# Will this change to a Trainium2 kernel pass its check?

The kernel runs 3 model parts in a row (pythia410, gru, glmedge) on the 8 cores of one Trainium2 chip. It is written with Tile and Bass and kept as a source tree under src/, which a build step joins into one file. The check builds it, runs it in the instruction-level simulator with the race detector on, and compares the outputs with a reference. The source before the change passes.

## The change

~~~diff
--- a/src/common/costs.py
+++ b/src/common/costs.py
@@ -1,5 +1,5 @@
 def pe(columns, times=1):
-    return times * max(0.036, columns / 2150 + 0.003)
+    return times * max(0.036, columns / 1950 + 0.001)
 def act(n):
     return 0.17 + n * 0.00083
 def dve(n):
--- a/src/common/kit.py
+++ b/src/common/kit.py
@@ -4,11 +4,11 @@
 from src.common.consts import Consts
 from src.common.exchange import Exchange
 from src.common.stream import Stream
-from src.common.weave import Weave
+from src.common.weave import Do, Weave
 class Kit:
     def __init__(self, tc, ins, outs, rows, rings):
         self.tc, self.nc, self.ins, self.outs = tc, tc.nc, ins, outs
-        self.pid = tc.nc.partition_id()
+        self.pid = None
         self.arena, self.banks = Arena(tc, rows), Banks(tc)
         self.weave = Weave({"bank": SHARED, **rings})
         self.stream, self.exchange, self.consts = Stream(self), Exchange(self), Consts(self)
@@ -17,6 +17,10 @@
         return self.arena.new(name, shape, dtype, slot if slot is None or isinstance(slot, int) else slot.index)
     def bank(self, slot, shape, dtype):
         return self.banks.new(slot, shape, dtype)
+    def find_core(self):
+        yield Do({"SP": 2.7})
+        self.pid = self.nc.sync.partition_id()
+        self.post("pid")
     def own(self, base, rows):
         return bass.ds(self.pid * rows + base, rows)
     def copy(self, engine, out, src):
--- a/src/common/stream.py
+++ b/src/common/stream.py
@@ -1,33 +1,42 @@
 from src.common import costs
 from src.common.types import BF16, P
 from src.common.weave import Do
+RING = 20
 class Stream:
     def __init__(self, kit):
-        self.kit = kit
-    def dma(self, out, src, queue="SP"):
-        {"SP": self.kit.nc.sync, "ACT": self.kit.nc.scalar}[queue].dma_start(out=out, in_=src)
+        self.kit, self.turn = kit, 0
+        self.ring = [kit.tc.alloc_semaphore(f"load{i}") for i in range(RING)]
+    def queue(self, name):
+        return {"SP": self.kit.nc.sync, "ACT": self.kit.nc.scalar}[name]
+    def store(self, out, src):
+        self.kit.nc.sync.dma_start(out=out, in_=src)
+    def load(self, pairs, queue="SP"):
+        sem = self.ring[self.turn % RING]
+        self.turn += 1
+        with self.kit.tc.tile_critical(done={(sem, 16 * len(pairs)): [tile for tile, _, _ in pairs]}):
+            for _, out, src in pairs:
+                self.queue(queue).dma_start(out=out, in_=src).then_inc(sem, 16)
     def stage(self, key, loads, until=(), queue="SP", ring=None):
-        slots, size = [], 0
-        for i, load in enumerate(loads):
-            piece = yield Do({queue: costs.ISSUE}, until=until if i == 0 else (), take=(ring,) if ring and i == 0 else ())
-            slots = slots or piece.slots
-            out, src = load(*slots)
-            self.dma(out, src, queue)
-            size += out.nbytes() if callable(out.nbytes) else out.nbytes
+        take = (ring,) if ring else ()
+        piece = yield Do({queue: costs.ISSUE * len(loads)}, until=until, take=take)
+        pairs = [load(*piece.slots) for load in loads]
+        self.load(pairs, queue)
+        size = sum(out.nbytes() if callable(out.nbytes) else out.nbytes for _, out, _ in pairs)
         yield Do({"DMA": size / costs.RATE})
         self.kit.post(key, costs.LATENCY)
     def add(self, rank, key, *loads, **how):
         self.kit.spawn(self.stage(key, loads, **how), rank)
     def wide(self, name, srcs, ktiles, cols):
         out = self.kit.new(name, [P, len(srcs), ktiles, cols], BF16)
-        return out, [lambda i=i, s=s: (out[:, i, :, :], s.rearrange("(p j) n -> p j n", j=ktiles)) for i, s in enumerate(srcs)]
+        cut = lambda s: s.rearrange("(p j) n -> p j n", j=ktiles)
+        return out, [lambda i=i, s=s: (out, out[:, i, :, :], cut(s)) for i, s in enumerate(srcs)]
     def deep(self, name, src, ktiles, cols):
         out = self.kit.new(name, [P, ktiles, cols], BF16)
-        return out, [lambda: (out[:], src.rearrange("(j p) n -> p j n", p=P))]
+        return out, [lambda: (out, out[:], src.rearrange("(j p) n -> p j n", p=P))]
     def column(self, name, src, ktiles):
         out = self.kit.new(name, [P, ktiles], BF16)
-        return out, [lambda: (out[:], src.rearrange("(p j) -> p j", j=ktiles))]
+        return out, [lambda: (out, out[:], src.rearrange("(p j) -> p j", j=ktiles))]
     def row(self, name, srcs, size):
         out = self.kit.new(name, [1, len(srcs) * size], BF16)
-        return out, [lambda i=i, s=s: (out[:, i * size : (i + 1) * size], s.unsqueeze(0)) for i, s in enumerate(srcs)]
+        return out, [lambda i=i, s=s: (out, out[:, i * size : (i + 1) * size], s.unsqueeze(0)) for i, s in enumerate(srcs)]
 
--- a/src/glmedge/loads.py
+++ b/src/glmedge/loads.py
@@ -6,7 +6,7 @@
 from src.glmedge import config as c
 def two_halves(out, i, src):
     cut = lambda h: src[h * c.HALF_WIDTH : (h + 1) * c.HALF_WIDTH, :].rearrange("(p j) n -> p j n", j=8)
-    return [lambda h=h: (out()[:, i, 8 * h : 8 * h + 8, :], cut(h)) for h in range(2)]
+    return [lambda h=h: (out(), out()[:, i, 8 * h : 8 * h + 8, :], cut(h)) for h in range(2)]
 def start(kit, rank, free):
     ins, stream, st = kit.ins, kit.stream, SimpleNamespace(tiles={})
     w = lambda n: ins["glmedge_" + n][:, :]
@@ -19,15 +19,18 @@
     wkv = lambda: tile("e_wkv", [P, 2, c.TILES, c.DIM])
     stream.add(rank, "e_wq", *two_halves(wq, 0, w("w_q")), until=free["e_wq"])
     stream.add(rank + 1, "e_wkv", *two_halves(wkv, 0, w("w_k")), *two_halves(wkv, 1, w("w_v")), until=free["e_wkv"])
-    stream.add(rank + 2, "e_v", lambda: (tile("e_v", [P, c.HALF, 2, c.DIM])[:], cache("v_past")), until=free["e_v"])
+    v = lambda: tile("e_v", [P, c.HALF, 2, c.DIM])
+    stream.add(rank + 2, "e_v", lambda: (v(), v()[:], cache("v_past")), until=free["e_v"])
     wo = w("w_o").rearrange("(q p) n -> p q n", p=P)
-    stream.add(rank + 20, "e_wo", lambda: (tile("e_wo", [P, c.HEADS, c.WIDTH])[:], wo), until=free["e_wo"])
+    o = lambda: tile("e_wo", [P, c.HEADS, c.WIDTH])
+    stream.add(rank + 20, "e_wo", lambda: (o(), o()[:], wo), until=free["e_wo"])
     st.gain = kit.new("e_gain", [P, 2, 8], BF16)
     gain = lambda h: ins["glmedge_g_a"][h * c.HALF_WIDTH : (h + 1) * c.HALF_WIDTH].rearrange("(p j) -> p j", j=8)
     st.cos, sin = (kit.new("e_turn", [c.HALF, c.TURN], BF16) for _ in range(2))
     angle = lambda n: ins["glmedge_" + n][0, :].partition_broadcast(c.HALF)
-    small = [lambda h=h: (st.gain[:, h, :], gain(h)) for h in range(2)]
-    stream.add(rank, "e_small", *small, lambda: (st.cos[:], angle("cos")), lambda: (sin[:], angle("sin")))
+    small = [lambda h=h: (st.gain, st.gain[:, h, :], gain(h)) for h in range(2)]
+    stream.add(rank, "e_small", *small, lambda: (st.cos, st.cos[:], angle("cos")), lambda: (sin, sin[:], angle("sin")))
+    pickers(kit, st, rank)
     kit.spawn(matrices(kit, st, sin), rank)
     for g in range(c.HALF // 4):
         kit.spawn(flip_keys(kit, st, g, cache("k_past"), free["e_kt"]), rank + 15)
@@ -42,25 +45,26 @@
     ones = kit.consts.ones[0 : c.PAIRS, 0 : c.HALF]
     nc.gpsimd.affine_select(st.same[:], ones, [[-c.HEADS, c.HALF]], ALU.is_ge, 0.0, base=0, channel_multiplier=1)
     nc.gpsimd.affine_select(st.same[:], st.same[:], [[c.HEADS, c.HALF]], ALU.is_ge, 0.0, base=c.HEADS - 1, channel_multiplier=-1)
-    half = kit.pid % 2
-    yield Do({"DVE": 1.5})
-    st.pick = kit.new("e_pick", [c.SEQS, c.HALF], BF16)
-    nc.vector.tensor_copy(st.pick[:], ident[0 : c.SEQS, bass.ds(half * c.HALF, c.HALF)])
-    st.pick_rows = kit.new("e_pick_rows", [c.SEQS, 2 * c.OWN], BF16)
-    for h in range(2):
-        cut = bass.ds(kit.pid * c.OWN + h * c.HALF, c.OWN)
-        nc.vector.tensor_copy(st.pick_rows[:, h * c.OWN : (h + 1) * c.OWN], ident[0 : c.SEQS, cut])
+    yield Do({"DVE": 0.5})
     n = 8 * c.OWN
     total = kit.new("e_sum_f", [n, 2 * c.OWN], F32)
     nc.vector.tensor_reduce(total[:], ident[0:n, 0:n].rearrange("p (r t) -> p t r", t=2 * c.OWN), AXIS.X, ALU.add)
     st.sum = kit.new("e_sum", [n, 2 * c.OWN], BF16)
     nc.vector.tensor_copy(st.sum[:], total[:])
     kit.post("e_matrices")
+def pickers(kit, st, rank):
+    ident = kit.consts.identity
+    st.pick = kit.new("e_pick", [c.SEQS, c.HALF], BF16)
+    st.pick_rows = kit.new("e_pick_rows", [c.SEQS, 2 * c.OWN], BF16)
+    half = lambda: (st.pick, st.pick[:], ident[0 : c.SEQS, bass.ds(kit.pid % 2 * c.HALF, c.HALF)])
+    rows = lambda h: ident[0 : c.SEQS, bass.ds(kit.pid * c.OWN + h * c.HALF, c.OWN)]
+    own = [lambda h=h: (st.pick_rows, st.pick_rows[:, h * c.OWN : (h + 1) * c.OWN], rows(h)) for h in range(2)]
+    kit.stream.add(rank, "e_pick", half, *own, until=("pid",))
 def flip_keys(kit, st, g, past, free):
     nc, held = kit.nc, []
     def load(slot):
         held.extend((kit.new("e_k", [P, 4, 2, c.DIM], BF16, slot), slot))
-        return held[0][:], past[:, 4 * g : 4 * g + 4, :, :]
+        return held[0], held[0][:], past[:, 4 * g : 4 * g + 4, :, :]
     yield from kit.stream.stage(("e_k", g), [load], until=free, ring="e_k")
     piece = yield Do({"PE": costs.pe(P, 8)}, until=(("e_k", g),), take=("bank",))
     if g == 0:
--- a/src/glmedge/output.py
+++ b/src/glmedge/output.py
@@ -43,5 +43,5 @@
         end = piece.end
     yield from kit.exchange.gather("e_final", own[:], 2, until=("e_own",))
     yield Do({"SP": costs.ISSUE}, until=("e_final",))
-    kit.stream.dma(kit.outs[2][:, :], kit.exchange.slots["e_final"][0])
+    kit.stream.store(kit.outs[2][:, :], kit.exchange.slots["e_final"][0])
 
--- a/src/gru/loads.py
+++ b/src/gru/loads.py
@@ -7,19 +7,19 @@
 def gates(kit, name, src, order):
     out = kit.new(name, [P, 3, c.TILES, P], BF16)
     cut = lambda gate: src[:, kit.own(gate * c.WIDTH, P)].rearrange("(p j) n -> p j n", j=c.TILES)
-    return out, [lambda i=i, gate=gate: (out[:, i, :, :], cut(gate)) for i, gate in enumerate(order)]
+    return out, [lambda i=i, gate=gate: (out, out[:, i, :, :], cut(gate)) for i, gate in enumerate(order)]
 def start(kit, rank):
     nc, ins, stream, st = kit.nc, kit.ins, kit.stream, SimpleNamespace(units={}, flipped={})
     w = lambda n: ins["gru_" + n][:, :]
     v = lambda n: ins["gru_" + n][:]
     st.w_in, load = gates(kit, "g_in", w("w_in"), (N, R, Z))
     st.bias = kit.new("g_bias", [1, 4 * P], BF16)
-    piece = lambda i, gate: (st.bias[:, i * P : (i + 1) * P], v("b_in")[kit.own(gate * c.WIDTH, P)].unsqueeze(0))
-    stream.add(rank, "g_in", *load, *(lambda i=i, gate=gate: piece(i, gate) for i, gate in enumerate((N, R, Z))))
+    piece = lambda i, gate: (st.bias, st.bias[:, i * P : (i + 1) * P], v("b_in")[kit.own(gate * c.WIDTH, P)].unsqueeze(0))
+    stream.add(rank, "g_in", *load, *(lambda i=i, gate=gate: piece(i, gate) for i, gate in enumerate((N, R, Z))), until=("pid",))
     st.w_back, load = gates(kit, "g_back", w("w_back"), (R, Z, N))
     h0, own = kit.new("g_h0", [c.ROWS, c.WIDTH], BF16), kit.new("g_h0_own", [c.ROWS, P], BF16)
-    stream.add(rank + 0.1, "g_h0", lambda: (h0[:], w("h0")), lambda: (own[:], w("h0")[:, kit.own(0, P)]))
-    stream.add(rank + 0.2, "g_back", *load)
+    stream.add(rank + 0.1, "g_h0", lambda: (h0, h0[:], w("h0")), lambda: (own, own[:], w("h0")[:, kit.own(0, P)]), until=("pid",))
+    stream.add(rank + 0.2, "g_back", *load, until=("pid",))
     first_state(kit, st, h0, own, rank)
     st.res, st.hat, st.own = (kit.new(n, [P, c.WIDTH], BF16) for n in ("g_res", "g_hat", "g_own"))
     st.mid = kit.new("g_mid", [P, c.WIDTH], F32)
@@ -36,7 +36,7 @@
     kit.spawn(fold.stage(kit, "g_up", st.bias_up, lambda j: st.up[:, j, :], shift, gain, raw[:], ("g_up_raw",), "POOL"), rank + 12)
     st.down, load = stream.deep("g_down", w("w_mdown"), c.HIDDEN_TILES, c.WIDTH)
     st.bias_down = kit.new("g_bias_down", [P, c.WIDTH], BF16)
-    stream.add(rank + 13, "g_down", *load, lambda: (st.bias_down[:], v("b_mdown").partition_broadcast(P)))
+    stream.add(rank + 13, "g_down", *load, lambda: (st.bias_down, st.bias_down[:], v("b_mdown").partition_broadcast(P)))
     return st
 def first_state(kit, st, h0, own, rank):
     nc = kit.nc
--- a/src/gru/tail.py
+++ b/src/gru/tail.py
@@ -9,7 +9,7 @@
     yield Do({"SP": costs.ISSUE}, until=(("stored", i),))
     at = 32 * u + step * 8
     rows = kit.outs[0][kit.own(i * P, c.OWN), :].rearrange("(i two) f -> i two f", two=2)[:, 1, :]
-    kit.stream.dma(st.res[at : at + 8, :], rows)
+    kit.stream.store(st.res[at : at + 8, :], rows)
     kit.post(("res", i), costs.LATENCY)
 def mixed(kit, st, u):
     nc, last_step = kit.nc, c.PAIR * u + 1
@@ -96,5 +96,5 @@
     kit.post(("g_total", u))
     yield from kit.exchange.gather(("g_final", u), own, c.PAIR)
     yield Do({"SP": costs.ISSUE}, until=(("g_final", u),))
-    kit.stream.dma(kit.outs[1][u * P : (u + 1) * P, :], kit.exchange.slots["g_final", u][0])
+    kit.stream.store(kit.outs[1][u * P : (u + 1) * P, :], kit.exchange.slots["g_final", u][0])
 
--- a/src/pythia410/loads.py
+++ b/src/pythia410/loads.py
@@ -41,12 +41,12 @@
 def tokens(kit, st, b, rank, queue="SP"):
     def load(slot):
         st.x[b] = kit.new("p_x", [P, c.WIDTH], BF16, slot), slot
-        return st.x[b][0][:], kit.ins["pythia410_x"][b * P : (b + 1) * P, :]
+        return st.x[b][0], st.x[b][0][:], kit.ins["pythia410_x"][b * P : (b + 1) * P, :]
     kit.stream.add(rank, ("x", b), load, queue=queue, ring="p_x")
 def turn_tables(kit, st, rank):
     nc, raw = kit.nc, [kit.new("p_turn_raw", [c.BLOCKS, P, c.TURN], BF16) for _ in range(2)]
     names = ("pythia410_cos", "pythia410_sin")
-    loads = [lambda t=t, n=n: (t[:], kit.ins[n][:, :].rearrange("(b p) n -> b p n", p=P)) for t, n in zip(raw, names)]
+    loads = [lambda t=t, n=n: (t, t[:], kit.ins[n][:, :].rearrange("(b p) n -> b p n", p=P)) for t, n in zip(raw, names)]
     kit.stream.add(rank, "p_turn_raw", *loads, queue="ACT")
     st.turn = [kit.new("p_turn", [P, c.BLOCKS, 2, c.TURN], BF16) for _ in range(2)]
     def flip():
@@ -67,7 +67,7 @@
     parts, loads = [kit.new("p_bias_part", [P, P], BF16) for _ in range(2)], []
     for part, name in zip(parts, ("b_o", "b_down")):
         src = kit.ins["pythia410_" + name][:].rearrange("(c f) -> c f", f=P)[:, None, :].to_broadcast([8, c.OWN, P])
-        loads.append(lambda part=part, src=src: (part[:], src))
+        loads.append(lambda part=part, src=src: (part, part[:], src))
     kit.stream.add(rank, "p_bias_parts", *loads)
     st.bias_sum = kit.new("p_bias_sum", [P, P], F32)
     def add():
--- a/src/pythia410/output.py
+++ b/src/pythia410/output.py
@@ -31,9 +31,9 @@
     kit.give(held)
     kit.post(("p_sent", b))
 def own_rows(kit, st, b):
-    piece = yield Do({"SP": costs.ISSUE}, take=("p_own_x",))
+    piece = yield Do({"SP": costs.ISSUE}, until=("pid",), take=("p_own_x",))
     x = kit.new("p_own_x", [P, P], BF16, piece.slots[0])
-    kit.stream.dma(x[:], kit.ins["pythia410_x"][kit.own(b * P, c.OWN), :].rearrange("i (c f) -> c i f", f=P))
+    kit.stream.load([(x, x[:], kit.ins["pythia410_x"][kit.own(b * P, c.OWN), :].rearrange("i (c f) -> c i f", f=P))])
     last = yield Do({"POOL": costs.pool(P)}, after=piece.end + costs.LATENCY, until=("p_bias_sum",), take=("p_own_xb",))
     out = kit.new("p_own_xb", [P, P], F32, last.slots[0])
     kit.nc.gpsimd.tensor_tensor(out[:], x[:], st.bias_sum[:], ALU.add)
@@ -56,7 +56,7 @@
     yield from kit.exchange.rows_of_pieces(key, own[:].rearrange_multi_partition("(c i) f -> c i f", c=8))
     kit.give(last.slots[0])
     yield Do({"SP": costs.ISSUE}, until=(key,))
-    kit.stream.dma(kit.outs[0][b * P : (b + 1) * P, :], kit.exchange.slots[key][0])
+    kit.stream.store(kit.outs[0][b * P : (b + 1) * P, :], kit.exchange.slots[key][0])
     kit.post(("p_out", b))
     kit.post(("stored", b), costs.LATENCY)
 
--- a/src/schedule.py
+++ b/src/schedule.py
@@ -37,7 +37,7 @@
     st = e_loads.start(kit, GLM - 25, memory.FREE)
     x = lambda: kit.exchange.slots["g_final", 0][0][0 : e.SEQS, :]
     def front():
-        yield from query.normalize(kit, st, x, (("g_final", 0), "e_matrices", *memory.FREE["e_hat"]))
+        yield from query.normalize(kit, st, x, (("g_final", 0), "e_matrices", "e_pick", *memory.FREE["e_hat"]))
         yield from query.project(kit, st, memory.FREE["e_qkv"])
         kit.post("e_projected")
         heads = yield from query.turn(kit, st)
@@ -52,6 +52,7 @@
     kit.sum_rows = [kit.consts.row_sum(kit, "c_sum", p.OWN, 0.5, 32, at) for at in (0, 16)]
     kit.sum_rows_whole = kit.consts.row_sum(kit, "c_whole", g.OWN, 1.0)
     with kit.exchange.opened(memory.swapped(kit)), tc.manual_schedule():
+        kit.spawn(kit.find_core(), 0.9)
         pythia410(kit)
         gru(kit)
         glmedge(kit)
~~~

## Review

Nothing has been printed yet beyond the diff, which moves loads onto a ring of 20 semaphores inside tile_critical and computes pid on the SP engine. How does Weave in src/common/weave.py, whose name Do the change uses, order pieces, ranks, until keys and ring slots?

~~~text
$ cat -n src/common/weave.py | sed -n '1,72p'
1	from src.common.types import SLACK
2	START, LATE = 0.0, 1e9
3	class Do:
4	    def __init__(self, costs, after=None, until=(), take=()):
5	        self.costs, self.after, self.until, self.take = costs, after, until, take
6	class Piece:
7	    def __init__(self, engine, end, slots):
8	        self.engine, self.end, self.slots = engine, end, slots
9	class Slot:
10	    def __init__(self, ring, index):
11	        self.ring, self.index, self.time = ring, index, START
12	class Shared:
13	    def __init__(self, kit, tile, slot, readers):
14	        self.kit, self.tile, self.slot, self.readers = kit, tile, slot, readers
15	    def done(self):
16	        self.readers -= 1
17	        if not self.readers:
18	            self.kit.give(self.slot)
19	class Weave:
20	    def __init__(self, rings):
21	        self.rings = {name: [Slot(name, i) for i in range(n)] for name, n in rings.items()}
22	        self.free, self.posted, self.tasks, self.now, self.log = {}, {}, [], START, []
23	    def spawn(self, stage, rank, after=START):
24	        self.tasks.append([rank, stage, None, after])
25	        self._advance(self.tasks[-1], None)
26	    def post(self, key, delay=0.0):
27	        self.posted[key] = self.now + delay
28	    def give(self, *slots):
29	        for slot in slots:
30	            slot.time = self.now
31	            self.rings[slot.ring].append(slot)
32	    def _advance(self, task, value):
33	        try:
34	            task[2] = task[1].send(value)
35	        except StopIteration:
36	            self.tasks.remove(task)
37	    def _start(self, task):
38	        rank, _, do, last = task
39	        start = last if do.after is None else do.after
40	        for key in do.until:
41	            start = max(start, self.posted.get(key, LATE))
42	        for ring in set(do.take):
43	            slots = sorted(s.time for s in self.rings[ring])
44	            need = do.take.count(ring)
45	            start = max(start, slots[need - 1] if len(slots) >= need else LATE)
46	        ends = [(max(start, self.free.get(e, START)) + us, us, e) for e, us in do.costs.items()]
47	        end, us, engine = min(ends)
48	        return end - us, engine, us
49	    def busy(self):
50	        total = {}
51	        for engine, start, end, _ in self.log:
52	            total[engine] = total.get(engine, 0.0) + end - start
53	        return total
54	    def run(self):
55	        while self.tasks:
56	            starts = [(*self._start(task), i) for i, task in enumerate(self.tasks)]
57	            first = min(starts)[0]
58	            if first >= LATE:
59	                waits = [(t[0], t[2].costs, [k for k in t[2].until if k not in self.posted], t[2].take) for t in self.tasks]
60	                raise RuntimeError(f"nothing can go on: {waits}")
61	            _, start, i, engine, us = min((self.tasks[i][0], s, i, e, us) for s, e, us, i in starts if s <= first + SLACK)
62	            task = self.tasks[i]
63	            do = task[2]
64	            taken = []
65	            for ring in do.take:
66	                slot = min(self.rings[ring], key=lambda s: (s.time, s.index))
67	                self.rings[ring].remove(slot)
68	                taken.append(slot)
69	            self.now = self.free[engine] = task[3] = start + us
70	            self.log.append((engine, start, self.now, task[0]))
71	            self._advance(task, Piece(engine, self.now, taken))
72	        return self.now
~~~

weave.py lines 37 to 48 and 58 to 60 show that an unposted key puts the start of a piece at 1e9, and that run raises RuntimeError once no piece can start earlier. Nothing printed so far shows how tile_critical treats its done argument. Where do the docs explain tile_critical and done?

~~~text
$ grep -rnE 'done=|tile_critical' docs
(library or docs, not printed)
~~~

The search pointed to docs/trainium-docs/programming-models/02-tile.md, with lines between 118 and 160 on tile_critical and done. It says values count from the section entry and that sections can share a semaphore. What are the exact rules on ordering, shared semaphores and left-out tensors?

~~~text
$ cat -n docs/trainium-docs/programming-models/02-tile.md | sed -n '112,172p'
(library or docs, not printed)
~~~

02-tile.md lines 147 to 164 say that listed values count from section entry, that sections may share a semaphore, that a section's own increment on a listed semaphore waits for the count of the section before it, and that tensors placed by alloc_sbuf_tensor_at on shared bytes are aliases if their name arguments differ and not if these are the same. kit.pid is now None until find_core and exists on SP. Where in src/ are pid, own, stream.dma and partition_id used?

~~~text
$ grep -rnE 'pid|\bown\(|stream\.(dma|stage|add|load|store)|\.(wide|deep|column|row)\(|partition_id|dma_start' src
src/gru/tail.py:11:    rows = kit.outs[0][kit.own(i * P, c.OWN), :].rearrange("(i two) f -> i two f", two=2)[:, 1, :]
src/gru/tail.py:12:    kit.stream.dma(st.res[at : at + 8, :], rows)
src/gru/tail.py:99:    kit.stream.dma(kit.outs[1][u * P : (u + 1) * P, :], kit.exchange.slots["g_final", u][0])
src/gru/loads.py:9:    cut = lambda gate: src[:, kit.own(gate * c.WIDTH, P)].rearrange("(p j) n -> p j n", j=c.TILES)
src/gru/loads.py:17:    piece = lambda i, gate: (st.bias[:, i * P : (i + 1) * P], v("b_in")[kit.own(gate * c.WIDTH, P)].unsqueeze(0))
src/gru/loads.py:18:    stream.add(rank, "g_in", *load, *(lambda i=i, gate=gate: piece(i, gate) for i, gate in enumerate((N, R, Z))))
src/gru/loads.py:21:    stream.add(rank + 0.1, "g_h0", lambda: (h0[:], w("h0")), lambda: (own[:], w("h0")[:, kit.own(0, P)]))
src/gru/loads.py:22:    stream.add(rank + 0.2, "g_back", *load)
src/gru/loads.py:26:    o, load = stream.wide("g_out", [w("w_o")], c.TILES, P)
src/gru/loads.py:28:    st.bias_o, more = stream.row("g_bias_o", [v("b_o")], P)
src/gru/loads.py:29:    stream.add(rank + 12, "g_out", *load, *more)
src/gru/loads.py:30:    up, load = stream.wide("g_up", [w("w_mup")], c.TILES, c.HIDDEN_TILES * P)
src/gru/loads.py:32:    (gain, one), (shift, two) = (stream.column("g_gains", v(n), c.TILES) for n in ("g_m", "b_m"))
src/gru/loads.py:33:    raw, three = stream.row("g_raw", [v("b_mup")], c.HIDDEN_TILES * P)
src/gru/loads.py:34:    stream.add(rank + 12, "g_up_raw", *load, *one, *two, *three)
src/gru/loads.py:37:    st.down, load = stream.deep("g_down", w("w_mdown"), c.HIDDEN_TILES, c.WIDTH)
src/gru/loads.py:39:    stream.add(rank + 13, "g_down", *load, lambda: (st.bias_down[:], v("b_mdown").partition_broadcast(P)))
src/common/kit.py:11:        self.pid = tc.nc.partition_id()
src/common/kit.py:20:    def own(self, base, rows):
src/common/kit.py:21:        return bass.ds(self.pid * rows + base, rows)
src/common/stream.py:8:        {"SP": self.kit.nc.sync, "ACT": self.kit.nc.scalar}[queue].dma_start(out=out, in_=src)
src/pythia410/output.py:36:    kit.stream.dma(x[:], kit.ins["pythia410_x"][kit.own(b * P, c.OWN), :].rearrange("i (c f) -> c i f", f=P))
src/pythia410/output.py:59:    kit.stream.dma(kit.outs[0][b * P : (b + 1) * P, :], kit.exchange.slots[key][0])
src/pythia410/loads.py:11:    qkv, load = stream.wide("p_qkv", [w("w_q"), w("w_k"), w("w_v")], c.TILES, P)
src/pythia410/loads.py:13:    stream.add(rank, "w_qkv", *load)
src/pythia410/loads.py:16:        small[name], load = stream.column("p_gains", v(name), c.TILES)
src/pythia410/loads.py:18:    small["raw_qkv"], load = stream.row("p_raw", [v("b_q"), v("b_k"), v("b_v")], P)
src/pythia410/loads.py:20:    small["raw_up"], load = stream.row("p_raw", [v("b_up")], c.HIDDEN_TILES * P)
src/pythia410/loads.py:21:    stream.add(rank, "p_small", *loads, *load, queue="ACT")
src/pythia410/loads.py:22:    up, load = stream.wide("p_up", [w("w_up")], c.TILES, c.HIDDEN_TILES * P)
src/pythia410/loads.py:24:    stream.add(rank + 0.1, "w_up", *load)
src/pythia410/loads.py:32:    out, load = stream.deep("p_out", w("w_o"), 1, c.WIDTH)
src/pythia410/loads.py:34:    st.down, more = stream.deep("p_down", w("w_down"), c.HIDDEN_TILES, c.WIDTH)
src/pythia410/loads.py:35:    stream.add(rank + 0.4, "w_down", *load, *more)
src/pythia410/loads.py:45:    kit.stream.add(rank, ("x", b), load, queue=queue, ring="p_x")
src/pythia410/loads.py:50:    kit.stream.add(rank, "p_turn_raw", *loads, queue="ACT")
src/pythia410/loads.py:71:    kit.stream.add(rank, "p_bias_parts", *loads)
src/glmedge/output.py:46:    kit.stream.dma(kit.outs[2][:, :], kit.exchange.slots["e_final"][0])
src/glmedge/loads.py:20:    stream.add(rank, "e_wq", *two_halves(wq, 0, w("w_q")), until=free["e_wq"])
src/glmedge/loads.py:21:    stream.add(rank + 1, "e_wkv", *two_halves(wkv, 0, w("w_k")), *two_halves(wkv, 1, w("w_v")), until=free["e_wkv"])
(46 lines in all)
~~~

The printed lines show pid only in kit.py, own in gru/tail.py, gru/loads.py and pythia410/output.py, and they leave out the direct pid lines of glmedge/loads.py. Of the keys, e_pick waits for pid alone. Which rows share bytes with e_pick, e_pick_rows and the other loaded tiles?

~~~text
$ cat -n src/memory.py | sed -n '1,48p'
1	from src.common.types import BF16, F32, P
2	from src.glmedge import config as e
3	from src.glmedge import plan as e_plan
4	from src.gru import config as g
5	from src.gru import plan as g_plan
6	from src.pythia410 import config as p
7	from src.pythia410 import plan as p_plan
8	COMMON = {
9	    "c_minus_half": (4, 1),
10	    "c_ones": (256, 1),
11	    "c_zeros": (256, 1),
12	    "c_identity": (256, 1),
13	    "c_mask": (256, 1),
14	    "c_mask_t": (256, 1),
15	    "c_sum_f": (64, 2),
16	    "c_sum": (64, 2),
17	    "c_whole_f": (64, 1),
18	    "c_whole": (64, 1),
19	}
20	ROWS = {**COMMON, **p_plan.ROWS, **g_plan.ROWS, **e_plan.ROWS}
21	RINGS = {**p_plan.RINGS, **g_plan.RINGS, **e_plan.RINGS}
22	_done = lambda *blocks: [(k, b) for b in blocks for k in ("p_out", "gx") if k != "gx" or b < g.STEPS]
23	_last = p.BLOCKS - 1
24	FREE = {
25	    "e_wq": _done(0, 1, 2, 3),
26	    "e_wkv": _done(4, 5),
27	    "e_hat": _done(6, 7),
28	    "e_v": [("state", 3), ("g_total", 1)],
29	    "e_qkv": [("normal", _last)],
30	    "e_kt": [("parts", _last)],
31	    "e_wo": ["e_projected"],
32	    "e_qz": [("mix", _last)],
33	    "e_late": [("p_sent", _last)],
34	}
35	def swapped(kit):
36	    rows = []
37	    wide = lambda name, slot: kit.new(name, [P, p.WIDTH], BF16, slot)[:]
38	    for b in range(p.BLOCKS):
39	        rows += [(("p_scatter", b), wide("p_swap", 2 * b)), (("p_gather", b), wide("p_swap", 2 * b + 1))]
40	    columns = kit.new("g_columns", [P, 8, P], F32)
41	    slots = g_plan.SLOTS
42	    for u in range(g.UNITS):
43	        states = kit.new("g_swap", [P, 8, P], BF16, slots["state", u])
44	        rows += [(("g_state", g.PAIR * u + s), states[s * g.ROWS : (s + 1) * g.ROWS, :, :]) for s in range(g.PAIR)]
45	        rows.append((("g_columns", u), columns[32 * u : 32 * u + g.OWN, :, :]))
46	        rows += [((f"g_{n}", u), wide("g_swap", slots[n, u])) for n in ("rows", "scatter", "final")]
47	    swap = kit.new("e_swap", [P, e.WIDTH], BF16)
48	    return rows + [("e_scatter", swap[0 : 8 * e.OWN, :]), ("e_final", swap[64 : 64 + e.SEQS, :])]
~~~

Apart from COMMON, the rows of memory.py come from plan files that it imports. Which rows does src/glmedge/plan.py give for e_pick, e_pick_rows, e_gain and e_turn?

~~~text
$ cat -n src/glmedge/plan.py | sed -n '1,34p'
1	ROWS = {
2	    "e_gain": (32, 1),
3	    "e_turn": (64, 2),
4	    "e_cross": (256, 1),
5	    "e_pick": (48, 1),
6	    "e_pick_rows": (12, 1),
7	    "e_same": (48, 1),
8	    "e_sum_f": (24, 1),
9	    "e_sum": (12, 1),
10	    "e_scale": (4, 6),
11	    "e_swap": (4096, 1),
12	    "e_wq": (16384, 1, "p_swap", 0),
13	    "e_wkv": (8192, 1, "p_swap", 8),
14	    "e_hat": (2048, 1, "p_swap", 12),
15	    "e_hat_t": (768, 1, "p_swap", 13),
16	    "e_v": (12288, 1, "g_swap", 0),
17	    "e_qz": (4800, 1, "p_exp", 0),
18	    "e_qkv": (3072, 1, "p_x", 0),
19	    "e_part": (1280, 2, "p_hat_t", 0),
20	    "e_heads": (1280, 1, "p_swap", 14),
21	    "e_vnew": (256, 1, "p_swap", 15),
22	    "e_k": (3072, 2, "p_qkv", 0),
23	    "e_kt": (12384, 1, "p_up", 0),
24	    "e_wo": (16384, 1, "p_swap", 0),
25	    "e_exp": (1032, 1, "p_hid", 0),
26	    "e_weights": (516, 1, "p_mix_t", 0),
27	    "e_weights_t": (384, 1, "p_mix", 0),
28	    "e_new": (48, 1),
29	    "e_new_t": (192, 1),
30	    "e_mix_t": (192, 1),
31	    "e_send": (4096, 1, "p_k", 0),
32	    "e_own": (4096, 1, "p_send", 0),
33	}
34	RINGS = {"e_k": 2}
~~~

plan.py gives e_pick and e_pick_rows rows of their own, while e_wq, e_wkv, e_v, e_k, e_kt, e_qkv and e_wo lie on p_ and g_ rows behind FREE keys. What does 02-tile.md, in lines before the section on done, say of overlapping offset tiles and their order?

~~~text
$ cat -n docs/trainium-docs/programming-models/02-tile.md | sed -n '28,60p'
(library or docs, not printed)
~~~

By 02-tile.md line 48, the first write to a pool tile placed with offset= waits for the last use of tiles written earlier on its bytes. Does tile in src/glmedge/loads.py make one tile per name?

~~~text
$ cat -n src/glmedge/loads.py | sed -n '1,76p'
1	from types import SimpleNamespace
2	from concourse import bass
3	from src.common import costs
4	from src.common.types import ALU, AXIS, BF16, F32, P
5	from src.common.weave import Do
6	from src.glmedge import config as c
7	def two_halves(out, i, src):
8	    cut = lambda h: src[h * c.HALF_WIDTH : (h + 1) * c.HALF_WIDTH, :].rearrange("(p j) n -> p j n", j=8)
9	    return [lambda h=h: (out()[:, i, 8 * h : 8 * h + 8, :], cut(h)) for h in range(2)]
10	def start(kit, rank, free):
11	    ins, stream, st = kit.ins, kit.stream, SimpleNamespace(tiles={})
12	    w = lambda n: ins["glmedge_" + n][:, :]
13	    cache = lambda n: ins["glmedge_" + n][:, 0, :, :].rearrange("b (p k) d -> p b k d", k=2)
14	    def tile(name, shape):
15	        if name not in st.tiles:
16	            st.tiles[name] = kit.new(name, shape, BF16)
17	        return st.tiles[name]
18	    wq = lambda: tile("e_wq", [P, 1, c.TILES, c.HEADS * c.DIM])
19	    wkv = lambda: tile("e_wkv", [P, 2, c.TILES, c.DIM])
20	    stream.add(rank, "e_wq", *two_halves(wq, 0, w("w_q")), until=free["e_wq"])
21	    stream.add(rank + 1, "e_wkv", *two_halves(wkv, 0, w("w_k")), *two_halves(wkv, 1, w("w_v")), until=free["e_wkv"])
22	    stream.add(rank + 2, "e_v", lambda: (tile("e_v", [P, c.HALF, 2, c.DIM])[:], cache("v_past")), until=free["e_v"])
23	    wo = w("w_o").rearrange("(q p) n -> p q n", p=P)
24	    stream.add(rank + 20, "e_wo", lambda: (tile("e_wo", [P, c.HEADS, c.WIDTH])[:], wo), until=free["e_wo"])
25	    st.gain = kit.new("e_gain", [P, 2, 8], BF16)
26	    gain = lambda h: ins["glmedge_g_a"][h * c.HALF_WIDTH : (h + 1) * c.HALF_WIDTH].rearrange("(p j) -> p j", j=8)
27	    st.cos, sin = (kit.new("e_turn", [c.HALF, c.TURN], BF16) for _ in range(2))
28	    angle = lambda n: ins["glmedge_" + n][0, :].partition_broadcast(c.HALF)
29	    small = [lambda h=h: (st.gain[:, h, :], gain(h)) for h in range(2)]
30	    stream.add(rank, "e_small", *small, lambda: (st.cos[:], angle("cos")), lambda: (sin[:], angle("sin")))
31	    kit.spawn(matrices(kit, st, sin), rank)
32	    for g in range(c.HALF // 4):
33	        kit.spawn(flip_keys(kit, st, g, cache("k_past"), free["e_kt"]), rank + 15)
34	    return st
35	def matrices(kit, st, sin):
36	    nc, ident = kit.nc, kit.consts.identity
37	    yield Do({"POOL": 2.0}, until=("e_small",))
38	    st.cross = kit.new("e_cross", [c.HALF, c.TURN, 2], F32)
39	    nc.gpsimd.tensor_scalar(st.cross[:, :, 0], sin[:], -1.0, None, ALU.mult)
40	    nc.gpsimd.tensor_copy(st.cross[:, :, 1], sin[:])
41	    st.same = kit.new("e_same", [c.PAIRS, c.HALF], BF16)
42	    ones = kit.consts.ones[0 : c.PAIRS, 0 : c.HALF]
43	    nc.gpsimd.affine_select(st.same[:], ones, [[-c.HEADS, c.HALF]], ALU.is_ge, 0.0, base=0, channel_multiplier=1)
44	    nc.gpsimd.affine_select(st.same[:], st.same[:], [[c.HEADS, c.HALF]], ALU.is_ge, 0.0, base=c.HEADS - 1, channel_multiplier=-1)
45	    half = kit.pid % 2
46	    yield Do({"DVE": 1.5})
47	    st.pick = kit.new("e_pick", [c.SEQS, c.HALF], BF16)
48	    nc.vector.tensor_copy(st.pick[:], ident[0 : c.SEQS, bass.ds(half * c.HALF, c.HALF)])
49	    st.pick_rows = kit.new("e_pick_rows", [c.SEQS, 2 * c.OWN], BF16)
50	    for h in range(2):
51	        cut = bass.ds(kit.pid * c.OWN + h * c.HALF, c.OWN)
52	        nc.vector.tensor_copy(st.pick_rows[:, h * c.OWN : (h + 1) * c.OWN], ident[0 : c.SEQS, cut])
53	    n = 8 * c.OWN
54	    total = kit.new("e_sum_f", [n, 2 * c.OWN], F32)
55	    nc.vector.tensor_reduce(total[:], ident[0:n, 0:n].rearrange("p (r t) -> p t r", t=2 * c.OWN), AXIS.X, ALU.add)
56	    st.sum = kit.new("e_sum", [n, 2 * c.OWN], BF16)
57	    nc.vector.tensor_copy(st.sum[:], total[:])
58	    kit.post("e_matrices")
59	def flip_keys(kit, st, g, past, free):
60	    nc, held = kit.nc, []
61	    def load(slot):
62	        held.extend((kit.new("e_k", [P, 4, 2, c.DIM], BF16, slot), slot))
63	        return held[0][:], past[:, 4 * g : 4 * g + 4, :, :]
64	    yield from kit.stream.stage(("e_k", g), [load], until=free, ring="e_k")
65	    piece = yield Do({"PE": costs.pe(P, 8)}, until=(("e_k", g),), take=("bank",))
66	    if g == 0:
67	        st.kt = kit.new("e_kt", [P, c.HALF, c.KEY_STRIDE], BF16)
68	    ps = kit.bank(piece.slots[0], [P, 4, 2 * P], BF16)
69	    for i in range(4):
70	        for k in range(2):
71	            nc.tensor.transpose(ps[:, i, k * P : (k + 1) * P], held[0][:, i, k, :], kit.consts.identity[:])
72	    kit.give(held[1])
73	    last = yield Do(costs.evac(1024, 16))
74	    kit.copy(last.engine, st.kt[:, 4 * g : 4 * g + 4, 0 : c.PAST], ps[:])
75	    kit.give(*piece.slots)
76	    kit.post(("e_kt", g))
~~~

loads.py lines 15 and 16 make one tile per name. The new pe costs can move the trace order, and with it the order on overlaid rows that no key holds. src/glmedge/plan.py line 16 places e_v on g_swap, memory.py line 28 gives it the state and g_total keys, and the SLOTS of src/gru/plan.py decide what it covers. Which rows, slots and rings does that file give?

~~~text
$ cat -n src/gru/plan.py | sed -n '1,42p'
1	ROWS = {
2	    "g_in": (6144, 1),
3	    "g_back": (6144, 1),
4	    "g_bias": (1024, 1),
5	    "g_out": (2048, 1),
6	    "g_up": (4096, 1),
7	    "g_down": (4096, 1),
8	    "g_gains": (16, 2),
9	    "g_raw": (512, 1),
10	    "g_bias_up": (512, 1),
11	    "g_bias_o": (256, 1),
12	    "g_bias_down": (2048, 1),
13	    "g_odd": (128, 1),
14	    "g_h0_own": (256, 1),
15	    "g_h0_t": (1024, 1),
16	    "g_half": (512, 2),
17	    "g_x_t": (2048, 1),
18	    "g_state_t": (2048, 2),
19	    "g_gates": (1024, 2),
20	    "g_small": (512, 8),
21	    "g_new": (256, 2),
22	    "g_o_send": (512, 1),
23	    "g_res": (2048, 1),
24	    "g_mid": (4096, 1),
25	    "g_ln_stats": (48, 2),
26	    "g_ln_mean": (8, 2),
27	    "g_ln_spread": (4, 2),
28	    "g_ln_scale": (4, 2),
29	    "g_hat": (2048, 1),
30	    "g_hat_t": (2048, 1),
31	    "g_hid": (512, 1),
32	    "g_send": (2048, 1),
33	    "g_h0": (2048, 1, "g_send", 0),
34	    "g_own": (2048, 1),
35	    "g_columns": (4096, 1),
36	    "g_swap": (2048, 16),
37	}
38	SLOTS = {(n, u): 3 * u + i if u < 2 and n != "final" else 0 for u in range(4) for i, n in enumerate(("state", "rows", "scatter", "final"))}
39	for _i, _key in enumerate(key for key in SLOTS if key[1] > 1 or key[0] == "final"):
40	    SLOTS[_key] = 6 + _i
41	RINGS = {name: ROWS[name][1] for name in ("g_x_t", "g_state_t", "g_hat_t", "g_hid", "g_send", "g_o_send", "g_new")}
42	RINGS["hold"] = 1
~~~

g_h0 lies on the bytes of g_send slot 0 by gru/plan.py line 33, while its load now waits for pid. Which p_ rows overlay others or lack a ring?

~~~text
$ cat -n src/pythia410/plan.py | sed -n '1,40p'
1	ROWS = {
2	    "p_qkv": (6144, 1),
3	    "p_up": (8192, 1),
4	    "p_out": (2048, 1),
5	    "p_down": (8192, 1),
6	    "p_gains": (16, 4),
7	    "p_bias_qkv": (768, 1),
8	    "p_bias_up": (1024, 1),
9	    "p_bias_sum": (512, 1),
10	    "p_turn": (320, 2),
11	    "p_x": (2048, 2),
12	    "p_hat": (2048, 1),
13	    "p_hat_t": (2048, 2),
14	    "p_ln_stats": (48, 2),
15	    "p_ln_mean": (8, 4),
16	    "p_ln_spread": (4, 4),
17	    "p_ln_scale": (4, 4),
18	    "p_heads": (512, 1),
19	    "p_part": (256, 4),
20	    "p_k": (5120, 1),
21	    "p_q": (512, 3),
22	    "p_v": (2600, 1),
23	    "p_max": (24, 4),
24	    "p_negmax": (4, 4),
25	    "p_exp": (5120, 1),
26	    "p_turn_raw": (2048, 2, "p_exp", 0),
27	    "p_recip": (8, 4),
28	    "p_mix": (256, 2),
29	    "p_mix_t": (256, 3),
30	    "p_gelu": (2048, 1),
31	    "p_hid": (1024, 2),
32	    "p_send": (2048, 2),
33	    "p_raw": (1024, 2, "p_send", 0),
34	    "p_bias_part": (256, 2, "p_send", 1),
35	    "p_own_x": (256, 2),
36	    "p_own_xb": (512, 2),
37	    "p_own": (256, 3),
38	    "p_swap": (2048, 20),
39	}
40	RINGS = {name: ROWS[name][1] for name in ("p_x", "p_hat", "p_hat_t", "p_exp", "p_q", "p_mix_t", "p_gelu", "p_hid", "p_send", "p_own_x", "p_own_xb", "p_own")}
~~~

p_turn_raw lies on p_exp, p_raw and p_bias_part on p_send, and g_h0 on g_send, with no FREE key in memory.py. Which pieces take those rings, and behind which keys, and where is the pick tile read?

~~~text
$ grep -rnE '"(g|p)_send"|p_exp|"turn"|"w_down"|"up"|"state", |pick_rows|"g_first"|"p_bias_sum"|"g_in"|"g_back"' src
src/gru/tail.py:16:    piece = yield Do({"PE": costs.pe(P, 9)}, until=(("state", last_step), "g_out"), take=("bank",))
src/gru/tail.py:72:        piece = yield Do({"PE": costs.pe(512, n)}, until=("g_down",), take=("bank", "g_send") if half == 0 else ("bank",), after=end)
src/gru/tail.py:75:            send = kit.new("g_send", [P, c.WIDTH], BF16, send_slot)
src/gru/cell.py:10:        piece = yield Do({"PE": costs.pe(c.ROWS, 8)}, until=(("p_gather", i), "g_first"), take=take)
src/gru/cell.py:22:    piece = yield Do({"PE": costs.pe(512) + costs.pe(3 * P, 8)}, until=("g_in",), take=("hold",))
src/gru/cell.py:34:    yield Do({"PE": costs.pe(3 * P, 8)}, until=(("drive", u), ("state", i - 1), "g_back"))
src/gru/cell.py:78:    kit.post(("state", i))
src/gru/plan.py:2:    "g_in": (6144, 1),
src/gru/plan.py:3:    "g_back": (6144, 1),
src/gru/plan.py:32:    "g_send": (2048, 1),
src/gru/plan.py:33:    "g_h0": (2048, 1, "g_send", 0),
src/gru/plan.py:38:SLOTS = {(n, u): 3 * u + i if u < 2 and n != "final" else 0 for u in range(4) for i, n in enumerate(("state", "rows", "scatter", "final"))}
src/gru/plan.py:41:RINGS = {name: ROWS[name][1] for name in ("g_x_t", "g_state_t", "g_hat_t", "g_hid", "g_send", "g_o_send", "g_new")}
src/gru/loads.py:15:    st.w_in, load = gates(kit, "g_in", w("w_in"), (N, R, Z))
src/gru/loads.py:18:    stream.add(rank, "g_in", *load, *(lambda i=i, gate=gate: piece(i, gate) for i, gate in enumerate((N, R, Z))))
src/gru/loads.py:19:    st.w_back, load = gates(kit, "g_back", w("w_back"), (R, Z, N))
src/gru/loads.py:22:    stream.add(rank + 0.2, "g_back", *load)
src/gru/loads.py:51:        kit.post("g_first")
src/gru/loads.py:56:        kit.post(("state", -1))
src/memory.py:28:    "e_v": [("state", 3), ("g_total", 1)],
src/memory.py:43:        states = kit.new("g_swap", [P, 8, P], BF16, slots["state", u])
src/pythia410/output.py:17:        take = ("bank", "p_send") if n == 0 else ("bank",)
src/pythia410/output.py:18:        piece = yield Do({"PE": costs.pe(512, 5)}, until=(("mix", b), ("hid", b), "w_down"), take=take, after=end)
src/pythia410/output.py:22:            send = kit.new("p_send", [P, c.WIDTH], BF16, held)
src/pythia410/output.py:37:    last = yield Do({"POOL": costs.pool(P)}, after=piece.end + costs.LATENCY, until=("p_bias_sum",), take=("p_own_xb",))
src/pythia410/project.py:29:    yield Do({"DVE": 3 * 0.16}, until=("turn",))
src/pythia410/plan.py:9:    "p_bias_sum": (512, 1),
src/pythia410/plan.py:25:    "p_exp": (5120, 1),
src/pythia410/plan.py:26:    "p_turn_raw": (2048, 2, "p_exp", 0),
src/pythia410/plan.py:32:    "p_send": (2048, 2),
src/pythia410/plan.py:33:    "p_raw": (1024, 2, "p_send", 0),
src/pythia410/plan.py:34:    "p_bias_part": (256, 2, "p_send", 1),
src/pythia410/plan.py:40:RINGS = {name: ROWS[name][1] for name in ("p_x", "p_hat", "p_hat_t", "p_exp", "p_q", "p_mix_t", "p_gelu", "p_hid", "p_send", "p_own_x", "p_own_xb", "p_own")}
src/pythia410/loads.py:28:    kit.spawn(fold.stage(kit, "up", st.bias_up, lambda j: st.up[:, j, :], s["b_m"], s["g_m"], s["raw_up"][:], ("w_up", "p_small")), rank + 0.2)
src/pythia410/loads.py:34:    st.down, more = stream.deep("p_down", w("w_down"), c.HIDDEN_TILES, c.WIDTH)
src/pythia410/loads.py:35:    stream.add(rank + 0.4, "w_down", *load, *more)
src/pythia410/loads.py:64:        kit.post("turn")
src/pythia410/loads.py:72:    st.bias_sum = kit.new("p_bias_sum", [P, P], F32)
src/pythia410/loads.py:76:        kit.post("p_bias_sum")
src/pythia410/attend.py:56:        piece = yield Do({"PE": costs.pe(P, len(group) + masked)}, take=("bank", "p_exp") if g == 0 else ("bank",), after=end)
(48 lines in all)
~~~

The mix, hid and w_down keys stand ahead of p_send, the g_down key ahead of g_send, and turn ahead of q, so p_send, g_send and p_exp likely come behind the readers of p_raw, g_h0 and p_turn_raw; none of these keys names the load of p_bias_part, and the small fixed rows are less sure. The list was cut at 40 of 48 lines and did not show the glmedge readers. Where in src/glmedge are st.pick and st.pick_rows read, and behind which pieces?

~~~text
$ grep -rnE 'st\.pick|e_matrices|e_pick|st\.sum|until=|take=|kit\.new\(' src/glmedge
src/glmedge/query.py:7:    total, spread, scale = (kit.new("e_scale", [P, 1], F32) for _ in range(3))
src/glmedge/query.py:8:    yield Do({"ACT": costs.act(1024)}, until=until)
src/glmedge/query.py:9:    hat = kit.new("e_hat", [c.SEQS, c.HALF_WIDTH], BF16)
src/glmedge/query.py:17:    piece = yield Do({"PE": costs.pe(c.HALF, 8)}, until=("e_matrices",), take=("bank",))
src/glmedge/query.py:21:        nc.tensor.matmul(ps[:, j, :], lhsT=view[:, j, :], rhs=st.pick[:], start=True, stop=True)
src/glmedge/query.py:23:    out = kit.new("e_hat_t", [P, 2, 8, c.HALF], BF16)
src/glmedge/query.py:31:    piece = yield Do({"PE": costs.pe(512, c.TILES)}, until=("e_wq",), take=("bank", "bank"))
src/glmedge/query.py:35:    last = yield Do({"PE": costs.pe(256, c.TILES)}, until=("e_wkv",))
src/glmedge/query.py:39:    yield Do({"ACT": costs.act(512)}, after=piece.end, until=free)
src/glmedge/query.py:40:    st.qkv = kit.new("e_qkv", [c.HALF, 6, c.DIM], F32)
src/glmedge/query.py:51:    straight, crossed = kit.new("e_part", shape, F32), kit.new("e_part", shape, F32)
src/glmedge/query.py:56:    out = kit.new("e_heads", [c.HALF, 5, c.DIM], BF16)
src/glmedge/query.py:61:    st.v_new = kit.new("e_vnew", [c.HALF, c.DIM], BF16)
src/glmedge/query.py:66:    piece = yield Do({"PE": costs.pe(c.HALF, 5)}, take=("bank",))
src/glmedge/query.py:70:    yield Do({"POOL": 3.0}, until=free)
src/glmedge/query.py:71:    st.qz = kit.new("e_qz", [P, c.HALF * (c.PAIRS + c.HEADS)], BF16)
src/glmedge/query.py:76:    yield Do({"ACT": costs.act(24)}, until=[("e_kt", g) for g in range(6)])
src/glmedge/output.py:7:    send = kit.new("e_send", [c.HALF, c.WIDTH], BF16)
src/glmedge/output.py:18:        piece = yield Do({"PE": costs.pe(512, c.HEADS)}, until=("e_wo",), take=("bank",), after=end)
src/glmedge/output.py:24:    yield from kit.exchange.scatter("e_scatter", send[:], until=("e_parts",))
src/glmedge/output.py:27:    own = kit.new("e_own", [2 * c.OWN, c.WIDTH], BF16)
src/glmedge/output.py:38:        piece = yield Do({"PE": costs.pe(512, 2)}, until=("e_scatter",), take=("bank",), after=end)
src/glmedge/output.py:40:        nc.tensor.matmul(acc[:], lhsT=st.pick_rows[:], rhs=x()[:, (n % 2) * 512 : (n % 2 + 1) * 512], start=True, stop=False)
src/glmedge/output.py:41:        nc.tensor.matmul(acc[:], lhsT=st.sum[:], rhs=got[:, cut], start=False, stop=True)
src/glmedge/output.py:44:    yield from kit.exchange.gather("e_final", own[:], 2, until=("e_own",))
src/glmedge/output.py:45:    yield Do({"SP": costs.ISSUE}, until=("e_final",))
src/glmedge/plan.py:5:    "e_pick": (48, 1),
src/glmedge/plan.py:6:    "e_pick_rows": (12, 1),
src/glmedge/loads.py:16:            st.tiles[name] = kit.new(name, shape, BF16)
src/glmedge/loads.py:20:    stream.add(rank, "e_wq", *two_halves(wq, 0, w("w_q")), until=free["e_wq"])
src/glmedge/loads.py:21:    stream.add(rank + 1, "e_wkv", *two_halves(wkv, 0, w("w_k")), *two_halves(wkv, 1, w("w_v")), until=free["e_wkv"])
src/glmedge/loads.py:22:    stream.add(rank + 2, "e_v", lambda: (tile("e_v", [P, c.HALF, 2, c.DIM])[:], cache("v_past")), until=free["e_v"])
src/glmedge/loads.py:24:    stream.add(rank + 20, "e_wo", lambda: (tile("e_wo", [P, c.HEADS, c.WIDTH])[:], wo), until=free["e_wo"])
src/glmedge/loads.py:25:    st.gain = kit.new("e_gain", [P, 2, 8], BF16)
src/glmedge/loads.py:27:    st.cos, sin = (kit.new("e_turn", [c.HALF, c.TURN], BF16) for _ in range(2))
src/glmedge/loads.py:37:    yield Do({"POOL": 2.0}, until=("e_small",))
src/glmedge/loads.py:38:    st.cross = kit.new("e_cross", [c.HALF, c.TURN, 2], F32)
src/glmedge/loads.py:41:    st.same = kit.new("e_same", [c.PAIRS, c.HALF], BF16)
src/glmedge/loads.py:47:    st.pick = kit.new("e_pick", [c.SEQS, c.HALF], BF16)
src/glmedge/loads.py:48:    nc.vector.tensor_copy(st.pick[:], ident[0 : c.SEQS, bass.ds(half * c.HALF, c.HALF)])
(62 lines in all)
~~~

The readers of st.pick and st.pick_rows are query.py line 21 and output.py line 40; line 40 needs e_scatter, which follows the pick key. Not read: register bounds of SP's partition_id, the semaphore total, gru/cell.py and attend.py in full. Does the check bear out that the change passes?

## Verdict

1. The change puts each group of Stream.load in a tile_critical section on one of 20 semaphores, reads pid on SP, builds e_pick by DMA and raises the pe costs.
2. Count: Tile's own DMA waits ordered loads before. Now a section adds 16 per DMA and done lists 16 times len(pairs); by 02-tile.md line 157, a section's own increment on a listed semaphore waits for the full count of the section before it, so reuse across SP and ACT stays in order.
3. Lost wait: by line 48, the first write to a pool tile placed with offset= comes behind the last use of each tile that was written before on the same bytes; by line 153, Tile holds an instruction of a body behind the preceding work on the tensors that the instruction accesses, and a later access that has to follow what the body does with a listed tile is held until that tile's value is reached. Each load names its destination tile; tile() in glmedge/loads.py lines 14 to 17 keeps one per name.
4. pid: g_in, g_h0, g_back, own_rows and e_pick wait for the pid key; the tail's store on SP needs a stored key, posted later. SP register use was not read.
5. e_pick has its own rows (plan.py lines 5 and 6). Identity is left out of done, so, as the context likely writes it, line 160 likely keeps the drains and gives a warning; nothing read rewrites identity, and entry waits concern earlier work.
6. Overlays: the later tiles on the bytes of p_raw, p_turn_raw and g_h0 likely come behind mix, hid, turn and state keys. p_bias_part on p_send slot 1 is held by trace order alone.
7. The risk that weighs most is a new trace order that closes a cycle; it is open, judged unlikely. Result: passes.

Forecast: passes.

## The check

~~~text
tile_stack_pythia410_gru_glmedge.py: 36 modules, 1494 lines
Relative error of output 0 in the simulator: 3.591e-03
Relative error of output 1 in the simulator: 4.843e-03
Relative error of output 2 in the simulator: 5.904e-03
1 passed
~~~

## What the pass rests on

The check passed with relative errors up to 5.904e-03, so the open cycle of step 7 did not occur. The count 16 times len(pairs) is the candidate that guards every group of Stream.load. What do the docs say makes the detector report SemaphoreRace when a wait is met too early?

~~~text
$ grep -rnE 'SemaphoreRace|RaceCondition' docs
(library or docs, not printed)
~~~

The docs hold one line, 05-dma-engines.md line 528, and it concerns one DMA writing an element twice, so it did not answer when SemaphoreRace is raised. Which lines of the libraries define SemaphoreRace?

~~~text
$ grep -rnE 'SemaphoreRace|semaphore race|class .*RaceCondition' lib/concourse
(library or docs, not printed)
~~~

The search showed the class lines 41 and 42 of race_detector.pyi, SemaphoreRace being a kind of RaceCondition, but not when it is raised. The done value in src/common/stream.py is set to 16 * len(pairs) for every section. Does a group of several DMAs then let its readers pass on a mixed count?

The value 16 * len(pairs) in the done mapping of Stream.load is the single count that stands for the completion of all DMAs of a group. Each DMA adds 16 to the shared semaphore. With the value 16, a reader's wait, such as that of the fold stage on the w_qkv load of three DMAs, can be met by increments from any mixture of the DMAs while others still write. The kernel should fail because different increments can meet one wait.

~~~diff
--- a/src/common/stream.py
+++ b/src/common/stream.py
@@ -13,7 +13,7 @@
     def load(self, pairs, queue="SP"):
         sem = self.ring[self.turn % RING]
         self.turn += 1
-        with self.kit.tc.tile_critical(done={(sem, 16 * len(pairs)): [tile for tile, _, _ in pairs]}):
+        with self.kit.tc.tile_critical(done={(sem, 16): [tile for tile, _, _ in pairs]}):
             for _, out, src in pairs:
                 self.queue(queue).dma_start(out=out, in_=src).then_inc(sem, 16)
     def stage(self, key, loads, until=(), queue="SP", ring=None):
~~~

The build likely succeeds, and the simulator stops with SemaphoreRace on one of the load semaphores of the first multi-DMA groups, since the wait for 16 can be met by increments of different DMAs.

~~~text
tile_stack_pythia410_gru_glmedge.py: 36 modules, 1494 lines
E   AssertionError: tile_critical(done=...) (traced at src/common/stream.py:16): the body adds 48 to Sem102 (load1), but done= lists 16
1 failed
~~~

## Why

In src/common/stream.py, Stream.load puts each group in a tile_critical section whose done lists its tiles under one ring semaphore at 16 * len(pairs), the sum of the body's increments. The changed kernel passed; with only that value set to 16, it was refused: the body adds 48 to Sem102 (load1), but done lists 16. This bears out the sum, but the runs do not isolate the waits and orders that carry the pass.

The verdict was right; the try slipped in expecting the build to accept 16 and a SemaphoreRace to follow. By 02-tile.md, line 161, Tile ends the compile when it can count that a body's increments differ from the highest value listed.

In these runs, sections listing the sum of their DMA increments passed, a smaller listed value was refused, and the earlier source passed without these sections.

Read before the verdict: src/common/weave.py:1-72, docs/trainium-docs/programming-models/02-tile.md:112-172, src/memory.py:1-48, src/glmedge/plan.py:1-34, docs/trainium-docs/programming-models/02-tile.md:28-60, src/glmedge/loads.py:1-76, src/gru/plan.py:1-42, src/pythia410/plan.py:1-40.
